# Will this change to a Trainium2 kernel pass its check?

The kernel runs 3 model parts in a row (siglip, confl, internlm) on the 8 cores of one Trainium2 chip. It is written with Tile and Bass and kept as a source tree under src/, which a build step joins into one file. The check builds it, runs it in the instruction-level simulator with the race detector on, and compares the outputs with a reference. The source before the change passes.

## The change

~~~diff
--- a/src/common/attention.py
+++ b/src/common/attention.py
@@ -52,7 +52,7 @@
 def out(nc, a, s, n, i, mix, bias, dh, rows):
     nc.vector.wait_ge(s.at_v, n + i + 1)
     nc.vector.tensor_scalar(mix(i % 2, i // 4), region(a, i, dh, rows), bias(i % 2), None, ALU.add).then_inc(s.at_x, 1)
-def run(nc, a, s, n, q, k, v, mix, bias, dh, rows, idle, ahead):
+def run(nc, a, s, n, q, k, v, mix, bias, dh, rows, idle, between):
     score(nc, a, s, n, 0, q, k)
     peak(nc, a, s, n, 0)
     power(nc, a, s, n, 0)
@@ -69,10 +69,10 @@
                 peak(nc, a, s, n, i + 2)
             turn(nc, a, s, n, i)
             keep(nc, a, s, n, i)
-        if i == COMBOS:
-            ahead()
         if i:
             weigh(nc, a, s, n, i - 1, v, dh, rows)
             if (i - 1) % 4 > 1:
                 out(nc, a, s, n, i - 1, mix, bias, dh, rows)
+        for step in between.get(i, ()):
+            step()
 
--- a/src/common/mlp.py
+++ b/src/common/mlp.py
@@ -18,12 +18,13 @@
         hooks.get(m, lambda: None)()
 def pieces(D):
     return [(u, lo, min(512, D - lo)) for u in range(2) for lo in range(0, D, 512)]
-def down(nc, a, s, h, n, D, lhs, sizes, w, ready, loaded, both, hooks, later=None):
+def steps(nc, a, s, h, n, D, lhs, sizes, w, ready, loaded, both, later=None):
     t, part, count = nc.tensor, a[f"part{h}"], len(pieces(D)) // 2
-    t.wait_ge(*loaded)
-    t.wait_ge(s.dn_act, n[1])
-    t.wait_ge(s.dn_dve, n[2])
-    for q, (u, lo, cols) in enumerate(pieces(D)):
+    def step(q, u, lo, cols):
+        if q == 0:
+            t.wait_ge(*loaded)
+            t.wait_ge(s.dn_act, n[1])
+            t.wait_ge(s.dn_dve, n[2])
         ps, dve = a.f32(2 + q % 2, cols), both and q % 2
         if q > 1:
             t.wait_ge(*((s.dn_dve, n[2] + q // 2) if dve else (s.dn_act, n[1] + (q // 2 if both else q - 1))))
@@ -36,12 +37,15 @@
         eng.wait_ge(s.dn_pe, n[0] + q + 1)
         out = part[:, u, lo : lo + cols]
         (eng.tensor_copy(out, ps) if dve else eng.copy(out, ps)).then_inc(s.dn_dve if dve else s.dn_act, 1)
+        if q % count == count - 1:
+            copies = n[1] + (q // 2 if both else q) + 1, n[2] + ((q + 1) // 2 if both else 0)
+            send = lambda: scatter(nc, a, s, h, u, D, copies)
+            send() if later is None else later.append(send)
+    return [lambda q=q, p=p: step(q, *p) for q, p in enumerate(pieces(D))]
+def down(todo, hooks):
+    for q, step in enumerate(todo):
+        step()
         hooks.get(q, lambda: None)()
-        if q % count == count - 1:
-            u and hooks.get("last", lambda: None)()
-            copies = n[1] + (q // 2 if both else q) + 1, n[2] + ((q + 1) // 2 if both else 0)
-            send = lambda u=u, copies=copies: scatter(nc, a, s, h, u, D, copies)
-            send() if later is None else later.append(send)
 def scatter(nc, a, s, h, u, D, copies):
     nc.gpsimd.wait_ge(s.dn_act, copies[0])
     nc.gpsimd.wait_ge(s.dn_dve, copies[1])
--- a/src/common/vectors.py
+++ b/src/common/vectors.py
@@ -42,8 +42,9 @@
         t.wait_ge(*load)
     for j in range(0, n, per):
         ps, k = a.f32(banks[j // per]), min(per, n - j)
-        if j // per > 1 or (j and banks[0] == banks[1]):
-            t.wait_ge(act[0], act[1] + j // per - (banks[0] != banks[1]))
+        before = [i for i in range(j // per) if banks[i] == banks[j // per]]
+        if before:
+            t.wait_ge(act[0], act[1] + before[-1] + 1)
         for i in range(k):
             x = t.matmul(ps[:, i * W : i * W + W], a["selg"][:, :], rows[:, j + i, :], start=True, stop=True, skip_group_check=True)
         x.then_inc(pe[0], 1)
--- a/src/confl/attn.py
+++ b/src/confl/attn.py
@@ -1,7 +1,7 @@
 from src.common import attention, mlp
-from src.confl import plan
+from src.confl import chain, plan
 from src.confl.config import D, DH
-def run(nc, a, s, stream, n, outs, pieces):
+def run(nc, a, s, stream, n, outs, pieces, k0):
     nc.tensor.wait_ge(s.rot_dve, 8)
     nc.tensor.wait_ge(s.rot_act, 4)
     rows = lambda hd: slice(64 * hd, 64 * hd + 64)
@@ -9,10 +9,12 @@
     k = lambda hd: a["kT"][:, 0, :]
     v = lambda c, hd: a["V"][:, c, hd * DH : hd * DH + DH]
     mix = lambda hd, h: a["mixT"][rows(hd), 0, h * 256 : h * 256 + 256]
-    out = lambda h: project(nc, a, s, stream, h, outs, tuple(x + h * y for x, y in zip(pieces, (4, 2, 2))))
-    attention.run(nc, a, s, n, q, k, v, mix, lambda hd: 0.0, DH, 64, 5, lambda: out(0))
-    out(1)
-def project(nc, a, s, stream, h, outs, pieces):
+    out = lambda h, both: project(nc, a, s, stream, h, outs, tuple(x + h * y for x, y in zip(pieces, (4, 2, 2))), both)
+    half0 = out(0, True)
+    attention.run(nc, a, s, n, q, k, v, mix, lambda hd: 0.0, DH, 64, 5, {5: half0[0:2], 6: half0[2:4]})
+    chain.collect(nc, a, s, 0, k0, 1.0)
+    mlp.down(out(1, False), {})
+def project(nc, a, s, stream, h, outs, pieces, both):
     lhs = lambda m, u: a["mixT"][:, 0, h * 256 + u * 128 : h * 256 + u * 128 + 128]
-    mlp.down(nc, a, s, h, pieces, D, lhs, [128], a["cw_o"], [(s.at_x, outs + 2 * h + 2)], stream.at(plan.WO), True, {})
+    return mlp.steps(nc, a, s, h, pieces, D, lhs, [128], a["cw_o"], [(s.at_x, outs + 2 * h + 2)], stream.at(plan.WO), both)
 
--- a/src/confl/conv.py
+++ b/src/confl/conv.py
@@ -62,5 +62,5 @@
             nc.scalar.activation(a["mixT"][:, 0, h * 256 : h * 256 + 256], a.b16(5 + h, 256), ACT.Silu, bias=vec("b_dw"), scale=vec("g_dw")).then_inc(s.cv_act, 1)
 def project(nc, a, s, stream, h, pieces, hooks):
     lhs = lambda m, u: a["mixT"][:, 0, h * 256 + u * 128 : h * 256 + u * 128 + 128]
-    mlp.down(nc, a, s, h, pieces, D, lhs, [128], a["cw_pw2"], [(s.cv_act, h + 1)], stream.at(plan.PW2), True, hooks)
+    mlp.down(mlp.steps(nc, a, s, h, pieces, D, lhs, [128], a["cw_pw2"], [(s.cv_act, h + 1)], stream.at(plan.PW2), True), hooks)
 
--- a/src/confl/ff.py
+++ b/src/confl/ff.py
@@ -8,5 +8,5 @@
 def down(nc, a, s, stream, h, f, n, pieces, load, hooks, later=None):
     lhs = lambda m, u: a[f"hid{h}"][:, m, u * 128 : u * 128 + 128]
     ready = [(s.up_act, n + m + 1) for m in range(len(FF))]
-    mlp.down(nc, a, s, h, pieces, D, lhs, FF, a[f"cw_{f}down"], ready, stream.at(load), False, hooks, later=later)
+    mlp.down(mlp.steps(nc, a, s, h, pieces, D, lhs, FF, a[f"cw_{f}down"], ready, stream.at(load), False, later), hooks)
 
--- a/src/confl/plan.py
+++ b/src/confl/plan.py
@@ -1,6 +1,7 @@
 from concourse import bass
 from src.confl.config import TAPS
-(F1UP, F1DOWN, WQ, WK, WV, WO, COS, SIN, B_F1, B_O, PW1U, PW1G, PW2, B_PW2, F2UP, F2DOWN, B_F2, NORMS) = range(15, 33)
+(F1UP, F1DOWN, WQ, WK, WV, WO, COS, SIN, B_F1, B_O, PW1U, PW1G, PW2, B_PW2, B_F2, NORMS) = range(15, 31)
+F2UP, F2DOWN = 51, 52
 ROW = {"b_f1down": (B_F1, 4), "b_o": (B_O, 5), "b_pw2": (B_PW2, 6), "b_f2down": (B_F2, 7)}
 NORM = ("f1", "a", "c", "f2", "out")
 def vectors(vec, row, ins, pid):
@@ -31,10 +32,11 @@
         put(PW1U + i, a["cw_pw1"][:, i, :, :], rows(g("w_pw1"), 8)[:, :, bass.ds(pid * 128 + 1024 * i, 128)])
     put(PW2, a["cw_pw2"][:, :, :], rows(g("w_pw2"), 1))
     row("b_pw2")
-    put(F2UP, a["cw_f2up"][:, :, :], rows(g("w_f2up"), 8))
-    put(F2DOWN, a["cw_f2down"][:, :, :], rows(g("w_f2down"), 4))
     row("b_f2down")
     for i, n in enumerate(NORM):
         for j in range(2):
             put(NORMS + 2 * i + j, a["rowL"][:, 2 * i + j, :], g(("g_", "b_")[j] + n).rearrange("(g w) -> g w", g=4))
+def load_last(nc, a, stream, ins):
+    stream.load(nc.sync, F2UP, a["cw_f2up"][:, :, :], rows(ins["confl_w_f2up"], 8))
+    stream.load(nc.sync, F2DOWN, a["cw_f2down"][:, :, :], rows(ins["confl_w_f2down"], 4))
 
--- a/src/internlm/plan.py
+++ b/src/internlm/plan.py
@@ -1,8 +1,8 @@
-FIRST = 42
-KEY = (*range(FIRST, FIRST + 6), FIRST + 7, FIRST + 15)
-VALS = (FIRST + 6, FIRST + 8, FIRST + 16, FIRST + 17)
-W = FIRST + 9
-WO = FIRST + 18
+FIRST = 40
+KEY = (*range(FIRST, FIRST + 6), FIRST + 7, FIRST + 8)
+VALS = (FIRST + 6, FIRST + 9, FIRST + 10, FIRST + 19)
+W = FIRST + 13
+WO = FIRST + 20
 KB, KQ, VB = 16, 8, 32
 def vectors(vec, row, ins):
     for t in range(2):
@@ -16,15 +16,12 @@
 def values(nc, a, stream, ins, c):
     src = ins["internlm_v_past"].rearrange("b k s e -> s (b k) e")
     stream.load(nc.sync, VALS[c], a[f"v{c}"][:, :, :], src[:, VB * c : VB * c + VB, :])
-def weights(nc, a, stream, ins):
-    lo, i = 0, W
-    for n in ("w_q", "w_k", "w_v"):
-        w = ins[f"internlm_{n}"]
+def weights(nc, a, stream, ins, which):
+    for i in which:
+        w, lo = ins[f"internlm_w_{'qkv'[i]}"], (0, 256, 384)[i]
         for t in range(2):
             out = a["iw_qkv"][:, 8 * t : 8 * t + 8, lo : lo + w.shape[1]]
-            stream.load(nc.sync, i, out, w[1024 * t : 1024 * t + 1024, :].rearrange("(p c) n -> p c n", c=8))
-            i += 1
-        lo += w.shape[1]
+            stream.load(nc.sync, W + 2 * i + t, out, w[1024 * t : 1024 * t + 1024, :].rearrange("(p c) n -> p c n", c=8))
 def last(nc, a, stream, ins):
     stream.load(nc.sync, WO, a["iw_o"][:, :, :], ins["internlm_w_o"].rearrange("(g p) n -> p g n", p=128))
 
--- a/src/prologue.py
+++ b/src/prologue.py
@@ -37,20 +37,22 @@
     wait(s.sct[1][1], 2)
     iplan.values(nc, a, stream, ins, 0)
     wait(s.sct[0][1], 3)
-    iplan.keys(nc, a, stream, ins, range(6, 7))
+    iplan.keys(nc, a, stream, ins, range(6, 8))
     wait(s.sct[1][1], 3)
     iplan.values(nc, a, stream, ins, 1)
     wait(s.gat[1], 3)
-    iplan.weights(nc, a, stream, ins)
-    iplan.keys(nc, a, stream, ins, range(7, 8))
+    iplan.values(nc, a, stream, ins, 2)
+    cplan.load_last(nc, a, stream, ins)
     wait(s.gat[1], 4)
-    iplan.values(nc, a, stream, ins, 2)
+    iplan.weights(nc, a, stream, ins, range(1))
+    wait(s.conv, 1)
+    iplan.weights(nc, a, stream, ins, range(1, 3))
     wait(s.sct[1][1], 6)
     iplan.values(nc, a, stream, ins, 3)
     iplan.last(nc, a, stream, ins)
 def columns(nc, a, s, vt, vc):
-    vectors.columns(nc, a, vt, a["rowT"], a.f32(4, vt.w), (s.vec_in3, 16 * len(vt.loads)), s.vec_pe)
-    vectors.keep(nc, a.f32(4, vt.w), a["taps"][:, :], (s.vec_pe, 3), s.vec_dve)
+    vectors.columns(nc, a, vt, a["rowT"], a.f32(0, vt.w), (s.vec_in3, 16 * len(vt.loads)), s.vec_pe)
+    vectors.keep(nc, a.f32(0, vt.w), a["taps"][:, :], (s.vec_pe, 3), s.vec_dve)
     vectors.keep(nc, a["colC"][:, 0 : vc.w], a["vecC"][:, 0 : vc.w], (s.vec_in2, 16 * len(vc.loads)), s.vec_dve)
     for eng in (nc.scalar, nc.vector):
         eng.wait_ge(s.vec_dve, 3)
--- a/src/schedule.py
+++ b/src/schedule.py
@@ -31,17 +31,17 @@
     start.run(nc, a, s, stream, S("b_q"), finish)
     sattn.run(nc, a, s, stream)
     table(nc, a, ACT.Gelu_apprx_tanh, 0)
-    schain.collect(nc, a, s, 0)
     schain.settle(nc, a, s, 0)
     own.launch(nc, a, s, 0, 0, 288)
-    nc.tensor.wait_ge(s.at_x, 4)
+    prologue.columns(nc, a, s, vt, vc)
     tables.norms(nc, a, s, stream)
+    schain.collect(nc, a, s, 1)
+    schain.settle(nc, a, s, 1)
+    own.launch(nc, a, s, 1, 0, 288)
     nc.vector.wait_ge(s.tab_act, 11)
     nc.tensor.wait_ge(s.tab_act, 11)
-    prologue.columns(nc, a, s, vt, vc)
-    schain.collect(nc, a, s, 1)
     up_bias = a["vecS"][:, vs.col["b_up"] : vs.col["b_up"] + 4], S("b_up_t")
-    sff.up(nc, a, s, stream, 0, up_bias, {0: lambda: schain.settle(nc, a, s, 1), 1: lambda: own.launch(nc, a, s, 1, 0, 288)})
+    sff.up(nc, a, s, stream, 0, up_bias, {})
     tables.expand(nc, a, s, stream, a["taps"])
     cqkv.clear(nc, a, s)
     sff.down(nc, a, s, stream, 0, {})
@@ -50,32 +50,33 @@
     table(nc, a, ACT.Silu, 1)
     tables.turn(nc, a, s)
     up1 = lambda h, hooks: ff.up(nc, a, s, stream, h, "f1", 10 + 4 * h, 2, C("b_f1up"), cplan.F1UP, hooks)
-    down1 = lambda h, hooks: ff.down(nc, a, s, stream, h, "f1", 10 + 4 * h, (24 + 4 * h, 18 + 4 * h, 6), cplan.F1DOWN, hooks)
+    down1 = lambda h, hooks: ff.down(nc, a, s, stream, h, "f1", 10 + 4 * h, (24 + 4 * h, 21 + 4 * h, 3), cplan.F1DOWN, hooks)
     up1(0, {2: lambda: take(1), 3: lambda: go(1, 1, 0)})
     down1(0, {0: lambda: out(1, 1)})
     nc.tensor.wait_ge(s.tab_dve, 3)
     key(0)
     up1(1, {1: lambda: got(0, 2, 0.5), 2: lambda: go(0, 2, 1), 3: lambda: own.launch(nc, a, s, 0, 2, 256, False)})
     down1(1, {})
-    cqkv.project(nc, a, s, stream, 0, 3, (26, 6), C1, {1: lambda: got(1, 2, 0.5), 2: lambda: go(1, 2, 1)})
+    cqkv.project(nc, a, s, stream, 0, 3, (29, 3), C1, {1: lambda: got(1, 2, 0.5), 2: lambda: go(1, 2, 1)})
     out(1, 2)
     cqkv.rotate(nc, a, s, 0)
-    cqkv.project(nc, a, s, stream, 1, 3, (26, 6), C1)
+    cqkv.project(nc, a, s, stream, 1, 3, (29, 3), C1)
     table(nc, a, ACT.Exp, 2)
     cqkv.rotate(nc, a, s, 1)
     for h in range(2):
         outputs.send(nc, s, full[0], a[f"y0_{h}"][:, :], h, s.yout0)
-    attn.run(nc, a, s, stream, 8, 4, (32, 26, 6))
+    attn.run(nc, a, s, stream, 8, 4, (32, 29, 3), 3)
     table(nc, a, ACT.Sigmoid, 3)
-    for h in range(2):
-        got(h, 3, 1.0)
-        go(h, 3, 2)
-        out(h, 3)
+    go(0, 3, 2)
+    out(0, 3)
     key(1)
-    nc.tensor.wait_ge(s.dn_act, 30)
-    nc.tensor.wait_ge(s.dn_dve, 10)
+    got(1, 3, 1.0)
+    go(1, 3, 2)
+    out(1, 3)
+    key(2)
+    nc.tensor.wait_ge(s.dn_act, 35)
+    nc.tensor.wait_ge(s.dn_dve, 5)
     conv.glu(nc, a, s, stream, 0, 4, C1)
-    key(2)
     conv.glu(nc, a, s, stream, 1, 4, C1)
     table(nc, a, ACT.Silu, 4)
     nc.tensor.wait_ge(s.kt_act, 6)
@@ -86,7 +87,7 @@
     conv.norm(nc, a, s, C1)
     nc.tensor.wait_ge(s.kt_act, 10)
     for j, h in enumerate((1, 0)):
-        conv.project(nc, a, s, stream, h, (40 + 4 * j, 30 + 2 * j, 10 + 2 * j), {})
+        conv.project(nc, a, s, stream, h, (40 + 4 * j, 35 + 2 * j, 5 + 2 * j), {})
     nc.tensor.wait_ge(s.cv_dve, 4)
     for h in (1, 0):
         got(h, 4, 1.0)
@@ -94,7 +95,7 @@
         out(h, 4)
         key(6 - h)
     up2 = lambda j, h, hooks: ff.up(nc, a, s, stream, h, "f2", 18 + 4 * j, 5, C("b_f2up"), cplan.F2UP, hooks)
-    down2 = lambda j, h, hooks, later=None: ff.down(nc, a, s, stream, h, "f2", 18 + 4 * j, (48 + 4 * j, 34 + 4 * j, 14), cplan.F2DOWN, hooks, later)
+    down2 = lambda j, h, hooks, later=None: ff.down(nc, a, s, stream, h, "f2", 18 + 4 * j, (48 + 4 * j, 39 + 4 * j, 9), cplan.F2DOWN, hooks, later)
     for t in range(2):
         iqkv.fold(nc, a, s, stream, C(f"ilm_g{t}"), t)
     up2(0, 1, {})
--- a/src/siglip/attn.py
+++ b/src/siglip/attn.py
@@ -1,5 +1,5 @@
-from src.common import attention, exchange, mlp, own, vectors
-from src.siglip import plan
+from src.common import attention, exchange, mlp
+from src.siglip import chain, plan
 from src.siglip.config import D, DH
 def run(nc, a, s, stream):
     q = lambda hd, t: a["qT"][:, hd, t * 128 : t * 128 + 128]
@@ -10,21 +10,14 @@
     for sem in (s.qk_dve, s.qk_act, s.v_act, s.v_dve):
         nc.tensor.wait_ge(sem, 2)
     nc.gpsimd.wait_ge(s.v_pe, 4)
-    nc.gpsimd.wait_ge(s.res_pe, 2)
     exchange.credit(nc, s, s.free, *(a[n][:] for n in ("recv0", "recv1", "hall0", "hall1")))
     nc.gpsimd.wait_ge(s.free, exchange.ARRIVE)
-    nc.tensor.wait_ge(s.res_act, 2)
-    attention.run(nc, a, s, 0, q, k, v, mix, bias, DH, 0, 5, lambda: project(nc, a, s, stream, 0))
-    project(nc, a, s, stream, 1)
-    loaded = [stream.at(i) for i in (plan.BO, plan.BD, plan.GM, plan.BM)]
-    vectors.spread(nc, a, (4, 7, 4, 7), a["brow"][:, 0:4, :], a["normS"], loaded, (s.tab_pe, 0), (s.tab_act, 0))
-    nc.tensor.wait_ge(s.tab_act, 4)
-    nc.vector.wait_ge(s.res_act, 2)
-    nc.vector.wait_ge(s.tab_act, 4)
-    for h in range(2):
-        own.prepare(nc, a, h, a["normS"][:, 0, :])
-def project(nc, a, s, stream, h):
+    half0 = project(nc, a, s, stream, 0, True)
+    attention.run(nc, a, s, 0, q, k, v, mix, bias, DH, 0, 5, {5: half0[0:2], 6: half0[2:4], 7: half0[4:6]})
+    chain.collect(nc, a, s, 0)
+    mlp.down(project(nc, a, s, stream, 1, False), {})
+def project(nc, a, s, stream, h, both):
     lhs = lambda m, u: a["mixT"][:, m, h * 256 + u * 128 : h * 256 + u * 128 + 128]
     ready = [(s.at_x, 2 * h + 1), (s.at_x, 2 * h + 2)]
-    mlp.down(nc, a, s, h, (6 * h, 3 * h, 3 * h), D, lhs, [128, 128], a["sw_o"], ready, stream.at(plan.WO), True, {})
+    return mlp.steps(nc, a, s, h, (6 * h, 3 * h, 3 * h), D, lhs, [128, 128], a["sw_o"], ready, stream.at(plan.WO), both)
 
--- a/src/siglip/entry.py
+++ b/src/siglip/entry.py
@@ -1,5 +1,7 @@
 from concourse import bass, mybir
+from src.common import own, vectors
 from src.common.rsqrt import rsqrt
+from src.siglip import plan
 from src.siglip.config import EPS, K, W
 ALU = mybir.AluOpType
 CUT = 5
@@ -38,17 +40,25 @@
     nc.scalar.copy(out[:, 0:CUT, :], view(0, CUT)).then_inc(s.n1_act, 1)
     nc.vector.wait_ge(s.n1_pe, 2 * t + 2)
     nc.vector.tensor_copy(out[:, CUT:K, :], view(2, K - CUT)).then_inc(s.n1_evd, 1)
+def norms(nc, a, s, stream):
+    nc.tensor.wait_ge(s.n1_act, 4)
+    nc.tensor.wait_ge(s.n1_evd, 4)
+    loaded = [stream.at(i) for i in (plan.BO, plan.BD, plan.GM, plan.BM)]
+    vectors.spread(nc, a, range(4), a["brow"][:, 0:4, :], a["normS"], loaded, (s.tab_pe, 0), (s.tab_act, 0))
 def residual_load(nc, a, s, ins, pid):
     for t in range(4):
         nc.gpsimd.dma_start(out=a["x64"][16 * t : 16 * t + 16, :], in_=ins["siglip_x"][bass.ds(pid * 16 + 128 * t, 16), :]).then_inc(s.res_in, 16)
 def residual(nc, a, s):
     nc.tensor.wait_ge(s.res_in, 64)
-    nc.tensor.wait_ge(s.qk_act, 2)
+    nc.tensor.wait_ge(s.tab_act, 4)
     for h in range(2):
-        ps, r = a.f32(5 + h, W), slice(32 * h, 32 * h + 32)
+        ps, r = a.f32(h, W), slice(32 * h, 32 * h + 32)
         for g in range(4):
             i = nc.tensor.matmul(ps[32 * g : 32 * g + 32, :], a["ident"][r, r], a["x64"][r, W * g : W * g + W], start=True, stop=True, skip_group_check=True)
         i.then_inc(s.res_pe, 1)
         nc.scalar.wait_ge(s.res_pe, h + 1)
         nc.scalar.copy(a["xown"][:, h, 0:W], ps).then_inc(s.res_act, 1)
+    nc.vector.wait_ge(s.res_act, 2)
+    for h in range(2):
+        own.prepare(nc, a, h, a["normS"][:, 0, :])
 
--- a/src/siglip/ff.py
+++ b/src/siglip/ff.py
@@ -11,5 +11,5 @@
     lhs = lambda m, u: a[f"hid{h}"][0 : FF[m], m, u * 128 : u * 128 + 128]
     ready = [(s.up_act, 5 * h + m + 1) for m in range(5)]
     nc.tensor.wait_ge(*stream.at(plan.DOWN_T))
-    mlp.down(nc, a, s, h, (12 + 6 * h, 6 + 6 * h, 6), D, lhs, FF, a["sw_down"], ready, stream.at(plan.DOWN), False, hooks)
+    mlp.down(mlp.steps(nc, a, s, h, (12 + 6 * h, 9 + 6 * h, 3), D, lhs, FF, a["sw_down"], ready, stream.at(plan.DOWN), False), hooks)
 
--- a/src/siglip/qkv.py
+++ b/src/siglip/qkv.py
@@ -10,7 +10,7 @@
         x = nc.gpsimd.memset(a[n][64:128, :, :], 0.0)
     x.then_inc(s.zero, 1)
 def fold(nc, a, s, stream):
-    t, w, ps, bias = nc.tensor, a["sw_qkv"], a.f32(0, 6), a["biasA"]
+    t, w, ps, bias = nc.tensor, a["sw_qkv"], folded(a), a["biasA"]
     t.wait_ge(s.col_act, 1)
     for i in range(3):
         t.wait_ge(*stream.at(plan.WQ + i))
@@ -19,6 +19,8 @@
             for c in range(K):
                 x = t.matmul(out, w[:, i, c, hd * DH : hd * DH + DH], bias[:, c : c + 1], start=c == 0, stop=c == K - 1, skip_group_check=True)
     x.then_inc(s.fold_pe, 1)
+def folded(a):
+    return a.bank[3][:, 256:262]
 def scale(nc, a, s, stream, i):
     nc.vector.wait_ge(s.col_act, 1)
     nc.vector.wait_ge(*stream.at(plan.WQ + i))
@@ -32,7 +34,7 @@
     x.then_inc(s.fold_k, 1)
 def biases(nc, a, s, rows):
     nc.vector.wait_ge(s.fold_pe, 1)
-    nc.vector.tensor_tensor(a["qkvb"][0:DH, :], a.f32(0, 6)[0:DH, :], rows[0:DH, 0:6], ALU.add).then_inc(s.fold_dve, 1)
+    nc.vector.tensor_tensor(a["qkvb"][0:DH, :], folded(a)[0:DH, :], rows[0:DH, 0:6], ALU.add).then_inc(s.fold_dve, 1)
 def keys(nc, a, s, h):
     t, h1, w = nc.tensor, a["h1"], a["sg_qkv"]
     t.wait_ge(s.n1_act, 2 * h + 2)
@@ -62,6 +64,7 @@
     t, h1, w = nc.tensor, a["h1"], a["sg_qkv"]
     t.wait_ge(s.fold_w, 2)
     t.wait_ge(s.fold_dve, 1)
+    t.wait_ge(s.res_act, 2)
     for u in range(4):
         ps = a.f32(u, QKV)
         for c in range(K):
--- a/src/siglip/start.py
+++ b/src/siglip/start.py
@@ -12,12 +12,13 @@
         if pair == 0:
             qkv.scale_k(nc, a, s, stream)
             finish()
+            qkv.fold(nc, a, s, stream)
         else:
             qkv.scale(nc, a, s, stream, 2)
+            qkv.biases(nc, a, s, rows)
+            entry.norms(nc, a, s, stream)
         qkv.keys(nc, a, s, pair)
-    qkv.fold(nc, a, s, stream)
-    qkv.biases(nc, a, s, rows)
+    entry.residual(nc, a, s)
     qkv.keep(nc, a, s)
     qkv.values(nc, a, s)
-    entry.residual(nc, a, s)
 
~~~

## Review

The diff reorders src/schedule.py: the columns, collect and settle calls move, and the dn_act and dn_dve counts change from 30 and 10 to 35 and 5. This look at src/schedule.py, named by the diff, asks in which order the stages are issued and what surrounds the moved calls.

~~~text
$ cat -n src/schedule.py | sed -n '1,80p'
1	from concourse import mybir
2	from src import prologue
3	from src.common import outputs, own, plan, vectors
4	from src.common.arena import Arena
5	from src.common.sems import Sems
6	from src.common.stream import Stream
7	from src.common.warm import table, warm
8	from src.confl import attn, chain, conv, ff, tables
9	from src.confl import plan as cplan
10	from src.confl import qkv as cqkv
11	from src.internlm import keys, mix, scores, spread
12	from src.internlm import qkv as iqkv
13	from src.siglip import attn as sattn
14	from src.siglip import chain as schain
15	from src.siglip import ff as sff
16	from src.siglip import start
17	ACT = mybir.ActivationFunctionType
18	BF = mybir.dt.bfloat16
19	def blocks(nc, a, s, stream, vs, vc, vt, full):
20	    S, C = (lambda n: a["vecS"][:, vs.col[n] :]), (lambda n: a["vecC"][:, vc.col[n] :])
21	    C1 = lambda n: C(n)[:, 0:1]
22	    key = lambda c: keys.chunk(nc, a, s, stream, c, (4, 7))
23	    got = lambda h, k, factor: chain.collect(nc, a, s, h, k, factor)
24	    take = lambda h: chain.handover(nc, a, s, h, 1, 288)
25	    go = lambda h, k, n: chain.settle(nc, a, s, h, k, n)
26	    out = lambda h, k: own.launch(nc, a, s, h, k, 256)
27	    def finish():
28	        vectors.keep(nc, a.f32(7, vs.w), a["vecS"][:, 0 : vs.w], (s.vec_pe, 2), s.vec_dve)
29	        for eng in (nc.scalar, nc.vector, nc.tensor):
30	            eng.wait_ge(s.vec_dve, 1)
31	    start.run(nc, a, s, stream, S("b_q"), finish)
32	    sattn.run(nc, a, s, stream)
33	    table(nc, a, ACT.Gelu_apprx_tanh, 0)
34	    schain.collect(nc, a, s, 0)
35	    schain.settle(nc, a, s, 0)
36	    own.launch(nc, a, s, 0, 0, 288)
37	    nc.tensor.wait_ge(s.at_x, 4)
38	    tables.norms(nc, a, s, stream)
39	    nc.vector.wait_ge(s.tab_act, 11)
40	    nc.tensor.wait_ge(s.tab_act, 11)
41	    prologue.columns(nc, a, s, vt, vc)
42	    schain.collect(nc, a, s, 1)
43	    up_bias = a["vecS"][:, vs.col["b_up"] : vs.col["b_up"] + 4], S("b_up_t")
44	    sff.up(nc, a, s, stream, 0, up_bias, {0: lambda: schain.settle(nc, a, s, 1), 1: lambda: own.launch(nc, a, s, 1, 0, 288)})
45	    tables.expand(nc, a, s, stream, a["taps"])
46	    cqkv.clear(nc, a, s)
47	    sff.down(nc, a, s, stream, 0, {})
48	    sff.up(nc, a, s, stream, 1, up_bias, {3: lambda: take(0), 4: lambda: go(0, 1, 0)})
49	    sff.down(nc, a, s, stream, 1, {1: lambda: out(0, 1)})
50	    table(nc, a, ACT.Silu, 1)
51	    tables.turn(nc, a, s)
52	    up1 = lambda h, hooks: ff.up(nc, a, s, stream, h, "f1", 10 + 4 * h, 2, C("b_f1up"), cplan.F1UP, hooks)
53	    down1 = lambda h, hooks: ff.down(nc, a, s, stream, h, "f1", 10 + 4 * h, (24 + 4 * h, 18 + 4 * h, 6), cplan.F1DOWN, hooks)
54	    up1(0, {2: lambda: take(1), 3: lambda: go(1, 1, 0)})
55	    down1(0, {0: lambda: out(1, 1)})
56	    nc.tensor.wait_ge(s.tab_dve, 3)
57	    key(0)
58	    up1(1, {1: lambda: got(0, 2, 0.5), 2: lambda: go(0, 2, 1), 3: lambda: own.launch(nc, a, s, 0, 2, 256, False)})
59	    down1(1, {})
60	    cqkv.project(nc, a, s, stream, 0, 3, (26, 6), C1, {1: lambda: got(1, 2, 0.5), 2: lambda: go(1, 2, 1)})
61	    out(1, 2)
62	    cqkv.rotate(nc, a, s, 0)
63	    cqkv.project(nc, a, s, stream, 1, 3, (26, 6), C1)
64	    table(nc, a, ACT.Exp, 2)
65	    cqkv.rotate(nc, a, s, 1)
66	    for h in range(2):
67	        outputs.send(nc, s, full[0], a[f"y0_{h}"][:, :], h, s.yout0)
68	    attn.run(nc, a, s, stream, 8, 4, (32, 26, 6))
69	    table(nc, a, ACT.Sigmoid, 3)
70	    for h in range(2):
71	        got(h, 3, 1.0)
72	        go(h, 3, 2)
73	        out(h, 3)
74	    key(1)
75	    nc.tensor.wait_ge(s.dn_act, 30)
76	    nc.tensor.wait_ge(s.dn_dve, 10)
77	    conv.glu(nc, a, s, stream, 0, 4, C1)
78	    key(2)
79	    conv.glu(nc, a, s, stream, 1, 4, C1)
80	    table(nc, a, ACT.Silu, 4)
~~~

The issue order is shown: old line 37 made the tensor queue wait for at_x 4 before tables.norms, and the change drops that line and puts prologue.columns first. The diff also rewrites the bank wait in src/common/vectors.py. This look, at that hunk's file, asks what spread, columns and keep wait for before they write PSUM or SBUF.

~~~text
$ cat -n src/common/vectors.py | sed -n '1,60p'
1	class Vectors:
2	    def __init__(self):
3	        self.n, self.w, self.col, self.loads, self.cuts = 0, 0, {}, [], []
4	    def add(self, name, ap, k=1, blocks=1, starts=(0,)):
5	        n = ap.shape[0]
6	        self.col[name] = self.w
7	        self.loads.append((self.n, n, ap))
8	        for b in range(blocks):
9	            m = n // blocks
10	            for c in range(k):
11	                self.cuts += [(self.w, self.n + b * m + c, m // k, k, p) for p in starts]
12	                self.w += 1
13	        self.n += n
14	class Columns:
15	    def __init__(self):
16	        self.w, self.col, self.loads = 0, {}, []
17	    def add(self, name, ap, k=1):
18	        self.col[name] = self.w
19	        self.loads.append((self.w, k, ap))
20	        self.w += k
21	def load_columns(eng, vec, tile, sem):
22	    for lo, k, ap in vec.loads:
23	        eng.dma_start(out=tile[:, lo : lo + k], in_=ap.rearrange("(p k) -> p k", k=k)).then_inc(sem, 16)
24	def load(eng, vec, row, sem):
25	    for lo, n, ap in vec.loads:
26	        eng.dma_start(out=row[:, lo : lo + n], in_=ap.rearrange("(r n) -> r n", r=1)).then_inc(sem, 16)
27	def columns(nc, a, vec, row, ps, loaded, sem, part=slice(None)):
28	    t, one = nc.tensor, a["ident"][0:1, 0:1]
29	    if not part.start:
30	        t.matmul(ps, a["ident"][:, :], a["sel"][:, 0, 16:17].broadcast_to([128, vec.w]), start=True, stop=True, skip_group_check=True)
31	    t.wait_ge(*loaded)
32	    for w, lo, n, k, p in vec.cuts[part]:
33	        x = t.matmul(ps[p : p + n, w : w + 1], row[:, lo : lo + (n - 1) * k + 1 : k], one, start=True, stop=True, skip_group_check=True)
34	    x.then_inc(sem, 1)
35	def keep(nc, ps, out, ready, sem):
36	    nc.vector.wait_ge(*ready)
37	    nc.vector.tensor_copy(out, ps).then_inc(sem, 1)
38	def spread(nc, a, banks, rows, out, loaded, pe, act):
39	    t, n, W = nc.tensor, rows.shape[1], rows.shape[2]
40	    per = 512 // W
41	    for load in loaded:
42	        t.wait_ge(*load)
43	    for j in range(0, n, per):
44	        ps, k = a.f32(banks[j // per]), min(per, n - j)
45	        if j // per > 1 or (j and banks[0] == banks[1]):
46	            t.wait_ge(act[0], act[1] + j // per - (banks[0] != banks[1]))
47	        for i in range(k):
48	            x = t.matmul(ps[:, i * W : i * W + W], a["selg"][:, :], rows[:, j + i, :], start=True, stop=True, skip_group_check=True)
49	        x.then_inc(pe[0], 1)
50	        nc.scalar.wait_ge(pe[0], pe[1] + j // per + 1)
51	        nc.scalar.copy(out[:, j : j + k, :], ps[:, 0 : k * W].rearrange("p (i w) -> p i w", i=k)).then_inc(act[0], 1)
~~~

The old spread waited on act when a bank came round again; the new form waits for the earlier use of the same bank only, so four distinct banks bring no act wait. Entry.norms uses range(4), and folded now sits in bank 3 at columns 256 to 261. This look at src/siglip/start.py, from the diff, asks what is issued between fold, biases and norms.

~~~text
$ cat -n src/siglip/start.py | sed -n '1,30p'
1	from src.siglip import entry, plan, qkv
2	def run(nc, a, s, stream, rows, finish):
3	    for pair in range(2):
4	        for j in range(2):
5	            entry.statistics(nc, a, 2 * pair + j, stream.at(plan.X0 + 2 * pair + j))
6	        entry.normalize(nc, a, s, pair)
7	        if pair == 0:
8	            qkv.scale(nc, a, s, stream, 0)
9	        for j in range(2):
10	            entry.turn(nc, a, s, 2 * pair + j)
11	            entry.keep(nc, a, s, 2 * pair + j)
12	        if pair == 0:
13	            qkv.scale_k(nc, a, s, stream)
14	            finish()
15	        else:
16	            qkv.scale(nc, a, s, stream, 2)
17	        qkv.keys(nc, a, s, pair)
18	    qkv.fold(nc, a, s, stream)
19	    qkv.biases(nc, a, s, rows)
20	    qkv.keep(nc, a, s)
21	    qkv.values(nc, a, s)
22	    entry.residual(nc, a, s)
~~~

The spread lines left open what the tensor queue waits for before bank 3 is rewritten. This look at src/siglip/entry.py, from the diff's norms hunk, asks which banks the first norm uses and which increments n1_act and n1_evd count.

~~~text
$ cat -n src/siglip/entry.py | sed -n '1,54p'
1	from concourse import bass, mybir
2	from src.common.rsqrt import rsqrt
3	from src.siglip.config import EPS, K, W
4	ALU = mybir.AluOpType
5	CUT = 5
6	def statistics(nc, a, t, loaded):
7	    v, x, st = nc.vector, a["xnat"][:, t, :], a["st1"][:, t, :, :]
8	    v.wait_ge(*loaded)
9	    for i in range(3):
10	        v.bn_stats(st[:, i, :], x[:, i * 384 : i * 384 + 384])
11	    v.drain()
12	    v.bn_aggr(a["mv1"][:, t, :], st)
13	def normalize(nc, a, s, pair):
14	    v, mv, nx = nc.vector, a["mv1"], a["nx1"][:, pair, :]
15	    v.drain()
16	    v.tensor_scalar(nx, mv[:, 2 * pair : 2 * pair + 2, 1], -1.0, -EPS, ALU.mult, ALU.add)
17	    r = rsqrt(v, nx, a["nw1"][:, pair, :, :])
18	    v.drain()
19	    for j in range(2):
20	        t = 2 * pair + j
21	        if pair:
22	            v.wait_ge(s.n1_pe, 2 * j + 2)
23	        v.tensor_scalar(a[f"xn1_{j}"][:, :], a["xnat"][:, t, :], mv[:, t, 0:1], r[:, j : j + 1], ALU.subtract, ALU.mult).then_inc(s.n1_dve, 1)
24	def turn(nc, a, s, t):
25	    p, xn = nc.tensor, a[f"xn1_{t % 2}"][:, :].rearrange("r (p c) -> r c p", c=K)
26	    p.wait_ge(s.n1_dve, t + 1)
27	    for first, last, b, sem in ((0, CUT, 0, s.n1_act), (CUT, K, 2, s.n1_evd)):
28	        if t > 1:
29	            p.wait_ge(sem, t - 1)
30	        for c in range(first, last):
31	            o = (c - first) * 128
32	            i = p.transpose(a.b16(b + t % 2)[:, o : o + 128], xn[:, c, :], a["ident"][:, :])
33	        i.then_inc(s.n1_pe, 1)
34	def keep(nc, a, s, t):
35	    out = a["h1"][:, :, t * 128 : t * 128 + 128]
36	    view = lambda b, n: a.b16(b + t % 2)[:, 0 : n * 128].rearrange("p (c t) -> p c t", c=n)
37	    nc.scalar.wait_ge(s.n1_pe, 2 * t + 1)
38	    nc.scalar.copy(out[:, 0:CUT, :], view(0, CUT)).then_inc(s.n1_act, 1)
39	    nc.vector.wait_ge(s.n1_pe, 2 * t + 2)
40	    nc.vector.tensor_copy(out[:, CUT:K, :], view(2, K - CUT)).then_inc(s.n1_evd, 1)
41	def residual_load(nc, a, s, ins, pid):
42	    for t in range(4):
43	        nc.gpsimd.dma_start(out=a["x64"][16 * t : 16 * t + 16, :], in_=ins["siglip_x"][bass.ds(pid * 16 + 128 * t, 16), :]).then_inc(s.res_in, 16)
44	def residual(nc, a, s):
45	    nc.tensor.wait_ge(s.res_in, 64)
46	    nc.tensor.wait_ge(s.qk_act, 2)
47	    for h in range(2):
48	        ps, r = a.f32(5 + h, W), slice(32 * h, 32 * h + 32)
49	        for g in range(4):
50	            i = nc.tensor.matmul(ps[32 * g : 32 * g + 32, :], a["ident"][r, r], a["x64"][r, W * g : W * g + W], start=True, stop=True, skip_group_check=True)
51	        i.then_inc(s.res_pe, 1)
52	        nc.scalar.wait_ge(s.res_pe, h + 1)
53	        nc.scalar.copy(a["xown"][:, h, 0:W], ps).then_inc(s.res_act, 1)
~~~

Entry.py shows turn using banks 0 to 3, with four chunks of 128 b16 columns at most in bank 3, and keep raising n1_evd for t=3 before the diff issues scale and biases on vector. Hazard A: norms may overwrite the fold sums before biases reads them. This look at src/siglip/qkv.py, from the fold hunk, asks what orders those two.

~~~text
$ cat -n src/siglip/qkv.py | sed -n '1,80p'
1	from concourse import mybir
2	from src.siglip import plan
3	from src.siglip.config import DH, HEADS, K, QKV, SCALE
4	ALU = mybir.AluOpType
5	ACT = mybir.ActivationFunctionType
6	BANKS = (4, 7, 5, 6)
7	def clear(nc, a, s):
8	    nc.gpsimd.wait_ge(s.vec_pe, 2)
9	    for n in ("sw_o", "qT", "kT", "mixT"):
10	        x = nc.gpsimd.memset(a[n][64:128, :, :], 0.0)
11	    x.then_inc(s.zero, 1)
12	def fold(nc, a, s, stream):
13	    t, w, ps, bias = nc.tensor, a["sw_qkv"], a.f32(0, 6), a["biasA"]
14	    t.wait_ge(s.col_act, 1)
15	    for i in range(3):
16	        t.wait_ge(*stream.at(plan.WQ + i))
17	        for hd in range(HEADS):
18	            out = ps[0:DH, 2 * i + hd : 2 * i + hd + 1]
19	            for c in range(K):
20	                x = t.matmul(out, w[:, i, c, hd * DH : hd * DH + DH], bias[:, c : c + 1], start=c == 0, stop=c == K - 1, skip_group_check=True)
21	    x.then_inc(s.fold_pe, 1)
22	def scale(nc, a, s, stream, i):
23	    nc.vector.wait_ge(s.col_act, 1)
24	    nc.vector.wait_ge(*stream.at(plan.WQ + i))
25	    gain = a["gainA"][:, :].unsqueeze(2).broadcast_to([128, K, QKV])
26	    nc.vector.tensor_tensor(a["sg_qkv"][:, i, :, :], a["sw_qkv"][:, i, :, :], gain, ALU.mult).then_inc(s.fold_w, 1)
27	def scale_k(nc, a, s, stream):
28	    nc.scalar.wait_ge(s.col_act, 1)
29	    nc.scalar.wait_ge(*stream.at(plan.WK))
30	    for c in range(K):
31	        x = nc.scalar.activation(a["sg_qkv"][:, 1, c, :], a["sw_qkv"][:, 1, c, :], ACT.Copy, scale=a["gainA"][:, c : c + 1])
32	    x.then_inc(s.fold_k, 1)
33	def biases(nc, a, s, rows):
34	    nc.vector.wait_ge(s.fold_pe, 1)
35	    nc.vector.tensor_tensor(a["qkvb"][0:DH, :], a.f32(0, 6)[0:DH, :], rows[0:DH, 0:6], ALU.add).then_inc(s.fold_dve, 1)
36	def keys(nc, a, s, h):
37	    t, h1, w = nc.tensor, a["h1"], a["sg_qkv"]
38	    t.wait_ge(s.n1_act, 2 * h + 2)
39	    t.wait_ge(s.n1_evd, 2 * h + 2)
40	    for g in range(4):
41	        i, hd = g // 2, g % 2
42	        t.wait_ge(*((s.fold_w, 1), (s.fold_k, 1))[i])
43	        ps = a.f32(BANKS[g])[0:DH, h * 256 : h * 256 + 256]
44	        for c in range(K):
45	            x = t.matmul(ps, w[:, i, c, hd * DH : hd * DH + DH], h1[:, c, h * 256 : h * 256 + 256], start=c == 0, stop=c == K - 1, skip_group_check=True)
46	        x.then_inc(s.qk_pe, 1)
47	def keep(nc, a, s):
48	    nc.vector.wait_ge(s.fold_dve, 1)
49	    for eng in (nc.vector, nc.scalar, nc.tensor):
50	        eng.wait_ge(s.zero, 1)
51	    for g in range(4):
52	        i, hd = g // 2, g % 2
53	        ps, b = a.f32(BANKS[g])[0:DH, :], a["qkvb"][0:DH, g : g + 1]
54	        if i:
55	            nc.scalar.wait_ge(s.fold_dve, 1)
56	            nc.scalar.wait_ge(s.qk_pe, 5 + g)
57	            nc.scalar.activation(a["kT"][0:DH, hd, :], ps, ACT.Identity, bias=b).then_inc(s.qk_act, 1)
58	        else:
59	            nc.vector.wait_ge(s.qk_pe, 5 + g)
60	            nc.vector.tensor_scalar(a["qT"][0:DH, hd, :], ps, b, SCALE, ALU.add, ALU.mult).then_inc(s.qk_dve, 1)
61	def values(nc, a, s):
62	    t, h1, w = nc.tensor, a["h1"], a["sg_qkv"]
63	    t.wait_ge(s.fold_w, 2)
64	    t.wait_ge(s.fold_dve, 1)
65	    for u in range(4):
66	        ps = a.f32(u, QKV)
67	        for c in range(K):
68	            x = t.matmul(ps, h1[:, c, u * 128 : u * 128 + 128], w[:, 2, c, :], start=c == 0, stop=c == K - 1)
69	        x.then_inc(s.v_pe, 1)
70	        eng, sem = ((nc.scalar, s.v_act), (nc.vector, s.v_dve))[u % 2]
71	        eng.wait_ge(s.v_pe, u + 1)
72	        (eng.tensor_copy if u % 2 else eng.copy)(a["V"][:, u, 0:QKV], ps).then_inc(sem, 1)
~~~

Qkv.py shows that biases on vector waits for fold_pe, while on the tensor queue only values waits for fold_dve among the lines read, and values comes after norms. Hazard A now turns on other fold_dve waits and on the row width of brow. This grep over src asks for the complete list of fold_dve, brow and normS lines.

~~~text
$ grep -rnE 'fold_dve|fold_pe|"brow"|"normS"|brow|normS' src
src/common/plan.py:18:                ("vecC", F, 128, 96), ("taps", F, 128, 17), ("brow", BF, 4, 8, 288), ("qkvb", F, 128, 6), ("biasL", BF, 128, 4, 256))
src/common/plan.py:44:    yield chain(86272, 94464, ("normS", BF, 128, 4, 288), ("normL", BF, 128, 8, 256))
src/common/sems.py:6:cv_act sent kt_pe kt_act il_pe il_dve il_act il_sq fold_dve il_fold
src/common/sems.py:7:fold_pe fold_w fold_k hand_pe y_dve""".split()
src/confl/tables.py:38:    vectors.spread(nc, a, (7, 7), a["brow"][:, 4:8, 0:256], a["biasL"], (), (s.tab_pe, 9), (s.tab_act, 9))
src/confl/plan.py:20:    row = lambda n: put(ROW[n][0], a["brow"][:, ROW[n][1], 0:256], g(n).rearrange("(g w) -> g w", g=4))
src/siglip/chain.py:8:    own.normalize(nc, a, s, h, 0, W, EPS, a["normS"][:, 2, :], a["normS"][:, 3, :])
src/siglip/chain.py:9:    own.prepare(nc, a, h, a["normS"][:, 1, :])
src/siglip/attn.py:20:    vectors.spread(nc, a, (4, 7, 4, 7), a["brow"][:, 0:4, :], a["normS"], loaded, (s.tab_pe, 0), (s.tab_act, 0))
src/siglip/attn.py:25:        own.prepare(nc, a, h, a["normS"][:, 0, :])
src/siglip/plan.py:29:        put(i, a["brow"][:, i - BO, :], g(n).rearrange("(g w) -> g w", g=4))
src/siglip/qkv.py:21:    x.then_inc(s.fold_pe, 1)
src/siglip/qkv.py:34:    nc.vector.wait_ge(s.fold_pe, 1)
src/siglip/qkv.py:35:    nc.vector.tensor_tensor(a["qkvb"][0:DH, :], a.f32(0, 6)[0:DH, :], rows[0:DH, 0:6], ALU.add).then_inc(s.fold_dve, 1)
src/siglip/qkv.py:48:    nc.vector.wait_ge(s.fold_dve, 1)
src/siglip/qkv.py:55:            nc.scalar.wait_ge(s.fold_dve, 1)
src/siglip/qkv.py:64:    t.wait_ge(s.fold_dve, 1)
~~~

The width of brow and the meaning of bank, f32 and b16 decide whether norms reaches columns 256 to 261 of bank 3. This grep over src, for the arena accessors the diff's folded and norms use, asks where bank, f32 and b16 are defined and with what sizes.

~~~text
$ grep -rnE 'def f32|def b16|bank|^(W|D|K|DH|QKV|HEADS|SCALE|EPS)\b|^\(?[A-Z, ]*\bW\b.*=|psum|PSUM' src
src/internlm/mix.py:23:    for n, bank in enumerate((0, 1, 2, 3)):
src/internlm/mix.py:26:            x = t.matmul(a.f32(bank), a["mixI"][:, g * 128 : g * 128 + 128], a["iw_o"][:, g, cols], start=g == 0, stop=g == 1)
src/internlm/mix.py:30:        (eng.tensor_copy if n % 2 else eng.copy)(part[:, cols], a.f32(bank)).then_inc(sem, 1)
src/internlm/config.py:2:K = 8
src/internlm/config.py:3:SCALE, EPS = 0.088388348, 1e-06
src/internlm/plan.py:4:W = FIRST + 9
src/internlm/scores.py:31:    return a.bank[1][:, 256:258]
src/internlm/qkv.py:26:    for m, (bank, lo) in enumerate(OUT):
src/internlm/qkv.py:29:            x = t.matmul(a.bank[bank][:, lo : lo + B], w, tokens.tile(a["hall1"], c, 1), start=c == 0, stop=c == K - 1)
src/internlm/keys.py:3:def chunk(nc, a, s, stream, c, banks):
src/internlm/keys.py:8:        ps, n = a.b16(banks[i]), 2 * c + i
src/internlm/keys.py:17:        src = a.b16(banks[i]).rearrange("p (r b q) -> p b q r", r=GROUP, b=plan.KB)
src/common/warm.py:1:def warm(nc, a, n, bank):
src/common/warm.py:4:        nc.tensor.matmul(a.f32(bank), a["ident"][:, :], zeros, start=True, stop=True, skip_group_check=True)
src/common/arena.py:12:        self.bank = [nc.alloc_psum_tensor(f"bank{i}", [128, 512], F32) for i in range(BANKS)]
src/common/arena.py:19:    def listed(self, names, banks, without=()):
src/common/arena.py:21:        return [self.t[n][(slice(None),) * len(self.t[n].shape)] for n in names] + [self.bank[b][:, :] for b in banks]
src/common/arena.py:24:    def f32(self, i, n=512):
src/common/arena.py:25:        return self.bank[i][:, 0:n]
src/common/arena.py:26:    def b16(self, i, n=1024):
src/common/arena.py:27:        return self.bank[i][:, :].bitcast(BF16)[:, 0:n]
src/common/vectors.py:38:def spread(nc, a, banks, rows, out, loaded, pe, act):
src/common/vectors.py:44:        ps, k = a.f32(banks[j // per]), min(per, n - j)
src/common/vectors.py:45:        if j // per > 1 or (j and banks[0] == banks[1]):
src/common/vectors.py:46:            t.wait_ge(act[0], act[1] + j // per - (banks[0] != banks[1]))
src/common/attention.py:44:    return a.bank[PV[i // 4][i % 2]][lo : lo + dh, 0:256]
src/confl/config.py:1:D, K, W = 1024, 8, 256
src/confl/config.py:2:DH, HEADS = 64, 2
src/confl/config.py:3:SCALE, EPS = 0.125, 1e-05
src/siglip/config.py:1:D, K, W = 1152, 9, 288
src/siglip/config.py:2:DH, HEADS, QKV = 72, 2, 144
src/siglip/config.py:3:SCALE, EPS = 0.11785113, 1e-06
~~~

The greps show brow with rows of 288, banks of 512 F32 columns in arena.py, and no tensor wait on fold_dve other than line 64 of qkv.py. Hazard B: normS, in the chain from 86272 that also holds normL, is now written in the first norm. This look at src/common/plan.py asks who else lies in those bytes.

~~~text
$ cat -n src/common/plan.py | sed -n '1,75p'
1	from concourse import mybir
2	BF, F = mybir.dt.bfloat16, mybir.dt.float32
3	SLAB = 208896
4	def chain(o, end, *items):
5	    out = {}
6	    for name, dtype, *shape in items:
7	        n = 4 if dtype == F else 2
8	        for s in shape[1:]:
9	            n *= s
10	        out[name] = (o, shape, dtype)
11	        o += -(-n // 32) * 32
12	    assert o <= end, (items[0][0], o, end)
13	    return out
14	def constants():
15	    yield chain(0, 2176, ("ident", BF, 128, 128), ("sel", BF, 128, 2, 32), ("gsum", F, 128, 128), ("selg", BF, 4, 128),
16	                ("perm", BF, 128, 128), ("fold", F, 128, 32), ("ident32", F, 128, 128), ("junk", F, 128, 8), ("ones", F, 128, 1))
17	    yield chain(2176, 11072, ("biasA", BF, 128, 9), ("gainA", F, 128, 9), ("colC", BF, 128, 96), ("vecS", F, 128, 64),
18	                ("vecC", F, 128, 96), ("taps", F, 128, 17), ("brow", BF, 4, 8, 288), ("qkvb", F, 128, 6), ("biasL", BF, 128, 4, 256))
19	def owner():
20	    both = lambda name, dtype, n: ((name + "0", dtype, 128, n), (name + "1", dtype, 128, n))
21	    yield chain(11072, 22528, ("xown", F, 128, 2, 288), *both("xn", BF, 288), *both("tmp", F, 288), ("normO", BF, 128, 2, 256),
22	                *both("hsend", BF, 288), ("st", F, 128, 2, 6), ("mv", F, 128, 2, 2), ("tot", F, 128, 2, 4), ("nw", F, 128, 2, 2, 4),
23	                *both("y0_", BF, 288), *both("y1_", BF, 256), ("y2", BF, 128, 256))
24	def exchange():
25	    both = lambda name, *shape: ((name + "0", BF, *shape), (name + "1", BF, *shape))
26	    yield chain(22528, 55296, *both("hall", 128, 8, 288), *both("part", 128, 2, 1152), *both("recv", 128, 2, 1152), *both("hid", 128, 5, 256))
27	    yield chain(22528, 50176, ("h1", BF, 128, 9, 512), ("xnat", BF, 128, 4, 1152), ("xn1_0", BF, 128, 1152), ("xn1_1", BF, 128, 1152),
28	                ("st1", F, 128, 4, 3, 6), ("mv1", F, 128, 4, 2), ("nx1", F, 128, 2, 2), ("nw1", F, 128, 2, 2, 2), ("x64", BF, 64, 1152))
29	    yield chain(50176, 55296, ("y2all", BF, 128, 8, 256))
30	def scratch():
31	    yield chain(55296, 67776, ("qT", BF, 128, 2, 512), ("kT", BF, 128, 2, 512), ("V", BF, 128, 4, 144), ("P", BF, 128, 3, 512),
32	                ("PT", BF, 128, 2, 512), ("mixT", BF, 128, 2, 512), ("sm", F, 128, 4, 4))
33	    yield chain(55296, 67776, ("rowS", BF, 1, 5632))
34	    yield chain(67776, 86272, ("cs", BF, 128, 2, 4, 32), ("cexp", BF, 128, 8, 128), ("cosT", BF, 128, 512), ("sinT", BF, 128, 512),
35	                ("swap", BF, 128, 128), ("diag", BF, 128, 15, 128), ("uT", BF, 128, 526), ("qraw", BF, 128, 512), ("kraw", BF, 128, 512),
36	                ("vraw", BF, 128, 2, 256), ("rt", F, 128, 2, 256), ("sig", F, 128, 2, 256), ("cst", F, 128, 4, 6), ("cmv", F, 128, 4, 2),
37	                ("csq", F, 128, 2, 4), ("ctot", F, 128, 2, 4), ("cstall", F, 128, 8, 8), ("cn", BF, 128, 4, 128))
38	    yield chain(68288, 70336, ("inverse", BF, 128, 3, 128))
39	    yield chain(77536, 86272, ("rowL", BF, 4, 10, 256))
40	    yield chain(67776, 86272, ("it1", F, 128, 256), ("it2", F, 128, 128), ("rot", F, 128, 128), ("prod", F, 128, 256), ("vT", BF, 128, 128),
41	                ("vN", BF, 128, 128), ("qI", BF, 128, 128, 2), ("sT", F, 128, 256), ("im", F, 128, 4), ("isum", F, 128, 8),
42	                ("iP", F, 128, 2, 128), ("iPb", BF, 128, 2, 128), ("idiag", BF, 128, 2, 128), ("iPT", BF, 128, 128, 2), ("mixI", BF, 128, 256))
43	def weights():
44	    yield chain(86272, 94464, ("normS", BF, 128, 4, 288), ("normL", BF, 128, 8, 256))
45	    yield chain(94880, 128480, ("sw_qkv", BF, 128, 3, 9, 144), ("sw_o", BF, 128, 2, 1152), ("sw_up", BF, 128, 9, 538), ("sw_down", BF, 128, 5, 1152))
46	    yield chain(94464, 102656, ("v0", BF, 128, 32, 128))
47	    yield chain(102656, 110848, ("v1", BF, 128, 32, 128))
48	    yield chain(112096, 128480, ("v2", BF, 128, 32, 128), ("v3", BF, 128, 32, 128))
49	    yield chain(128480, 175584, ("cw_f1up", BF, 128, 8, 512), ("cw_f1down", BF, 128, 4, 1024), ("cw_qkv", BF, 128, 3, 8, 128), ("cw_o", BF, 128, 1, 1024),
50	                ("cw_pw1", BF, 128, 2, 8, 128), ("cw_pw2", BF, 128, 1, 1024), ("cw_f2up", BF, 128, 8, 512), ("cw_f2down", BF, 128, 4, 1024))
51	    yield chain(128480, 144864, ("iw_qkv", BF, 128, 16, 512))
52	    yield chain(144864, 153056, ("iw_o", BF, 128, 2, 2048))
53	    yield chain(175584, SLAB, ("kTc", BF, 128, 128, 128))
54	    yield chain(191968, 208352, ("rowT", BF, 1, 2048), ("sg_qkv", BF, 128, 3, 9, 144))
55	def tables():
56	    for part in (constants, owner, exchange, scratch, weights):
57	        yield from part()
~~~

Still open is whether anything besides the kernel's semaphores orders biases and norms. This look at src/common/arena.py, where the grep showed alloc_psum_tensor at line 12 and listed at line 19, asks whether banks are plain tensors with manual semaphores or tracked tiles.

~~~text
$ cat -n src/common/arena.py | sed -n '1,40p'
1	import math
2	from concourse import mybir
3	BF16, F32 = mybir.dt.bfloat16, mybir.dt.float32
4	SIZE = {BF16: 2, F32: 4}
5	BANKS = 8
6	class Arena:
7	    def __init__(self, nc, nbytes):
8	        self.nc = nc
9	        slab = nc.alloc_sbuf_tensor("arena", [128, nbytes], mybir.dt.uint8)
10	        self.base, self.nbytes = nc.lookup_mloc(slab).addr, nbytes
11	        self.t = {}
12	        self.bank = [nc.alloc_psum_tensor(f"bank{i}", [128, 512], F32) for i in range(BANKS)]
13	    def place(self, table):
14	        for name, (offset, shape, dtype) in table.items():
15	            need = math.prod(shape[1:]) * SIZE[dtype]
16	            assert offset % 32 == 0 and offset + need <= self.nbytes, (name, offset, need)
17	            assert name not in self.t, name
18	            self.t[name] = self.nc.alloc_sbuf_tensor_at(name, shape, dtype, offset=self.base + offset)
19	    def listed(self, names, banks, without=()):
20	        names = [n for n in self.t if n not in without] if names is None else names.split()
21	        return [self.t[n][(slice(None),) * len(self.t[n].shape)] for n in names] + [self.bank[b][:, :] for b in banks]
22	    def __getitem__(self, name):
23	        return self.t[name]
24	    def f32(self, i, n=512):
25	        return self.bank[i][:, 0:n]
26	    def b16(self, i, n=1024):
27	        return self.bank[i][:, :].bitcast(BF16)[:, 0:n]
~~~

The loads of plan.BO, BD, GM and BM come before the spread, so a gate on them could order norms after biases. This look at src/prologue.py, from the diff's wait hunk, asks what the sync queue waits for before and after those loads.

~~~text
$ cat -n src/prologue.py | sed -n '1,60p'
1	from src.common import consts, vectors
2	from src.common.exchange import ARRIVE
3	from src.confl import plan as cplan
4	from src.internlm import plan as iplan
5	from src.siglip import entry, qkv
6	from src.siglip import plan as splan
7	def first(nc, a, s, stream, ins, vs, vc, vt):
8	    splan.vectors(vs, ins)
9	    vectors.load(nc.scalar, vs, a["rowS"], s.vec_in)
10	    splan.load(nc, a, stream, ins)
11	    consts.make(nc, a, s)
12	    nc.sync.wait_ge(*stream.at(splan.WV))
13	    splan.load_rest(nc, a, s, stream, ins)
14	    pid = nc.sync.partition_id()
15	    cplan.load(nc, a, stream, ins, pid)
16	    cplan.vectors(vc, vt, ins, pid)
17	    iplan.vectors(vc, vt, ins)
18	    vectors.load(nc.sync, vt, a["rowT"], s.vec_in3)
19	    vectors.load_columns(nc.sync, vc, a["colC"], s.vec_in2)
20	    nc.tensor.wait_ge(s.con_dve, 1)
21	    ps, loaded = a.f32(7, vs.w), (s.vec_in, 16 * len(vs.loads))
22	    vectors.columns(nc, a, vs, a["rowS"], ps, loaded, s.vec_pe, slice(0, 18))
23	    nc.scalar.wait_ge(s.vec_pe, 1)
24	    nc.scalar.copy(a["biasA"][:, :], ps[:, 0:9])
25	    nc.scalar.copy(a["gainA"][:, :], ps[:, 9:18]).then_inc(s.col_act, 1)
26	    qkv.clear(nc, a, s)
27	    entry.residual_load(nc, a, s, ins, nc.gpsimd.partition_id())
28	    nc.tensor.wait_ge(s.col_act, 1)
29	    vectors.columns(nc, a, vs, a["rowS"], ps, loaded, s.vec_pe, slice(18, None))
30	def later(nc, a, s, stream, ins):
31	    wait = lambda sem, n: nc.sync.wait_ge(sem, ARRIVE * n)
32	    wait(s.gat[0], 1)
33	    iplan.keys(nc, a, stream, ins, range(3))
34	    wait(s.sct[0][1], 2)
35	    nc.sync.wait_ge(s.vec_pe, 3)
36	    iplan.keys(nc, a, stream, ins, range(3, 6))
37	    wait(s.sct[1][1], 2)
38	    iplan.values(nc, a, stream, ins, 0)
39	    wait(s.sct[0][1], 3)
40	    iplan.keys(nc, a, stream, ins, range(6, 7))
41	    wait(s.sct[1][1], 3)
42	    iplan.values(nc, a, stream, ins, 1)
43	    wait(s.gat[1], 3)
44	    iplan.weights(nc, a, stream, ins)
45	    iplan.keys(nc, a, stream, ins, range(7, 8))
46	    wait(s.gat[1], 4)
47	    iplan.values(nc, a, stream, ins, 2)
48	    wait(s.sct[1][1], 6)
49	    iplan.values(nc, a, stream, ins, 3)
50	    iplan.last(nc, a, stream, ins)
51	def columns(nc, a, s, vt, vc):
52	    vectors.columns(nc, a, vt, a["rowT"], a.f32(4, vt.w), (s.vec_in3, 16 * len(vt.loads)), s.vec_pe)
53	    vectors.keep(nc, a.f32(4, vt.w), a["taps"][:, :], (s.vec_pe, 3), s.vec_dve)
54	    vectors.keep(nc, a["colC"][:, 0 : vc.w], a["vecC"][:, 0 : vc.w], (s.vec_in2, 16 * len(vc.loads)), s.vec_dve)
55	    for eng in (nc.scalar, nc.vector):
56	        eng.wait_ge(s.vec_dve, 3)
~~~

Prologue lines 12 and 13 issue load_rest after WV on sync; arena.py places banks with alloc_psum_tensor. Hazard A: no order seen between biases and the rewrite of bank 3. Hazard B looks closed in the listed chains. This look at src/siglip/plan.py, where the grep showed brow at line 29, asks which semaphores gate those loads.

~~~text
$ cat -n src/siglip/plan.py | sed -n '1,50p'
1	from src.siglip.config import DH
2	X0, X1, X2, X3, WQ, WK, WV, UP, DOWN, DOWN_T, WO, BO, BD, GM, BM = range(15)
3	def vectors(vec, ins):
4	    g = lambda n: ins[f"siglip_{n}"]
5	    for n in ("b_a", "g_a"):
6	        vec.add(n, g(n), 9)
7	    for n in ("b_q", "b_k", "b_v"):
8	        vec.add(n, g(n), 1, 2)
9	    vec.add("b_up", g("b_up")[0:512], 4)
10	    vec.add("b_up_t", g("b_up")[512:538])
11	def rows(w, k):
12	    return w.rearrange("(p c) n -> p c n", c=k)
13	def load(nc, a, stream, ins):
14	    g = lambda n: ins[f"siglip_{n}"]
15	    x = g("x").rearrange("(t p) n -> p t n", p=128)
16	    for t in range(4):
17	        stream.load(nc.sync, X0 + t, a["xnat"][:, t, :], x[:, t, :])
18	    for i, n in enumerate(("w_q", "w_k", "w_v")):
19	        stream.load(nc.sync, WQ + i, a["sw_qkv"][:, i, :, :], rows(g(n), 9))
20	def load_rest(nc, a, s, stream, ins):
21	    g = lambda n: ins[f"siglip_{n}"]
22	    put = lambda i, out, in_: stream.load(nc.sync, i, out, in_)
23	    put(UP, a["sw_up"][:, :, :], rows(g("w_up"), 9))
24	    put(DOWN, a["sw_down"][:, 0:4, :], rows(g("w_down")[0:512, :], 4))
25	    put(DOWN_T, a["sw_down"][0:26, 4, :], g("w_down")[512:538, :])
26	    nc.sync.wait_ge(s.zero, 1)
27	    put(WO, a["sw_o"][0:DH, :, :], g("w_o").rearrange("(h p) n -> p h n", p=DH))
28	    for i, n in ((BO, "b_o"), (BD, "b_down"), (GM, "g_m"), (BM, "b_m")):
29	        put(i, a["brow"][:, i - BO, :], g(n).rearrange("(g w) -> g w", g=4))
~~~

Hazard C: projection steps now run inside attention on banks 2 and 3 at i of 5, 6 and 7 in siglip, before attention has ended. This look at src/common/attention.py, from the diff's between hunk, asks which banks attention writes and reads then, and which waits guard them.

~~~text
$ cat -n src/common/attention.py | sed -n '1,78p'
1	from concourse import mybir
2	from src.common.warm import warm
3	ALU = mybir.AluOpType
4	ACT = mybir.ActivationFunctionType
5	AX = mybir.AxisListType
6	COMBOS = 8
7	PV = ((2, 3), (4, 7))
8	def score(nc, a, s, n, i, q, k):
9	    if n + i > 1:
10	        nc.tensor.wait_ge(s.at_e, n + i - 1)
11	    nc.tensor.matmul(a.f32(i % 2), q(i % 2, i // 2), k(i % 2), start=True, stop=True).then_inc(s.at_s, 1)
12	def peak(nc, a, s, n, i):
13	    nc.vector.wait_ge(s.at_s, n + i + 1)
14	    nc.vector.tensor_reduce(a["sm"][:, i % 4, 0:1], a.f32(i % 2), AX.X, ALU.max, negate=True).then_inc(s.at_m, 1)
15	def power(nc, a, s, n, i):
16	    sm = a["sm"][:, i % 4, :]
17	    nc.scalar.wait_ge(s.at_m, n + i + 1)
18	    if n + i > 2:
19	        nc.scalar.wait_ge(s.at_t, n + i - 2)
20	    nc.scalar.activation(a["P"][:, i % 3, :], a.f32(i % 2), ACT.Exp, bias=sm[:, 0:1], accum_out=sm[:, 1:2]).then_inc(s.at_e, 1)
21	def scale(nc, a, s, n, i):
22	    v, sm = nc.vector, a["sm"][:, i % 4, :]
23	    v.wait_ge(s.at_e, n + i + 1)
24	    v.reciprocal(sm[:, 2:3], sm[:, 1:2])
25	    v.drain()
26	    if n + i > 2:
27	        v.wait_ge(s.at_t, n + i - 2)
28	    v.tensor_scalar(a["inverse"][:, i % 3, :], a["ident"][:, :], sm[:, 2:3], None, ALU.mult).then_inc(s.at_p, 1)
29	def turn(nc, a, s, n, i):
30	    t, P, ps = nc.tensor, a["P"][:, i % 3, :], a.f32(5 + i % 2)
31	    t.wait_ge(s.at_p, n + i + 1)
32	    if n + i > 1:
33	        t.wait_ge(s.at_c, n + i - 1)
34	    for c in range(4):
35	        x = t.matmul(ps[:, c * 128 : c * 128 + 128], P[:, c * 128 : c * 128 + 128], a["inverse"][:, i % 3, :], start=True, stop=True, skip_group_check=True)
36	    x.then_inc(s.at_t, 1)
37	def keep(nc, a, s, n, i):
38	    nc.scalar.wait_ge(s.at_t, n + i + 1)
39	    if n + i > 1:
40	        nc.scalar.wait_ge(s.at_v, n + i - 1)
41	    nc.scalar.copy(a["PT"][:, i % 2, :], a.f32(5 + i % 2)).then_inc(s.at_c, 1)
42	def region(a, i, dh, rows):
43	    lo = rows * (i % 2)
44	    return a.bank[PV[i // 4][i % 2]][lo : lo + dh, 0:256]
45	def weigh(nc, a, s, n, i, v, dh, rows):
46	    nc.tensor.wait_ge(s.at_c, n + i + 1)
47	    c0 = (i // 2 % 2) * 128
48	    po = region(a, i, dh, rows)[:, c0 : c0 + 128]
49	    for c in range(4):
50	        x = nc.tensor.matmul(po, v(c, i % 2), a["PT"][:, i % 2, c * 128 : c * 128 + 128], start=c == 0, stop=c == 3, skip_group_check=True)
51	    x.then_inc(s.at_v, 1)
52	def out(nc, a, s, n, i, mix, bias, dh, rows):
53	    nc.vector.wait_ge(s.at_v, n + i + 1)
54	    nc.vector.tensor_scalar(mix(i % 2, i // 4), region(a, i, dh, rows), bias(i % 2), None, ALU.add).then_inc(s.at_x, 1)
55	def run(nc, a, s, n, q, k, v, mix, bias, dh, rows, idle, ahead):
56	    score(nc, a, s, n, 0, q, k)
57	    peak(nc, a, s, n, 0)
58	    power(nc, a, s, n, 0)
59	    score(nc, a, s, n, 1, q, k)
60	    peak(nc, a, s, n, 1)
61	    warm(nc, a, idle, PV[0][0])
62	    for i in range(COMBOS + 1):
63	        if i < COMBOS:
64	            if i + 1 < COMBOS:
65	                power(nc, a, s, n, i + 1)
66	            scale(nc, a, s, n, i)
67	            if i + 2 < COMBOS:
68	                score(nc, a, s, n, i + 2, q, k)
69	                peak(nc, a, s, n, i + 2)
70	            turn(nc, a, s, n, i)
71	            keep(nc, a, s, n, i)
72	        if i == COMBOS:
73	            ahead()
74	        if i:
75	            weigh(nc, a, s, n, i - 1, v, dh, rows)
76	            if (i - 1) % 4 > 1:
77	                out(nc, a, s, n, i - 1, mix, bias, dh, rows)
~~~

The loads of brow wait for s.zero at line 26 of src/siglip/plan.py, not for fold_dve, so they do not order norms after biases. Attention lines 7 and 72 to 77 show banks 2 and 3 read out for i of 2 and 3, before the first step waits for at_x. Hazard A stays unguarded; does the check report it as a data race?

## Verdict

1. The change moves fold's sums to bank 3, columns 256 to 261, and issues biases (vector), then norms (tensor), before the second keys.
2. Before, fold used bank 0, values waited for fold_dve (qkv.py line 64), and norms ran after attention on banks 4 and 7.
3. Now norms spreads four rows over banks 0 to 3. W is 288 and per is 512 // 288 = 1, so the fourth matmul writes columns 0 to 287 of bank 3, including 256 to 261, on all 128 partitions. In bank 3 turn (entry.py lines 27 to 32) stays below column 256: 4 chunks of 128 b16.
4. Norms waits for n1_act 4, n1_evd 4 and the brow loads. On vector, keep raises n1_evd to 4, then scale and biases follow, so that count does not cover biases' read. Distinct banks bring no act wait. The loads are gated by zero (siglip/plan.py line 26). The tensor wait on fold_dve is in values, after norms. This hazard should fire: biases' read and the spread's write are unordered.
5. normS shares no bytes in the chains of common/plan.py. In siglip, steps on banks 2 and 3 inside attention follow at_x 2, raised by out for i of 2 and 3. Residual precedes values on tensor, so v_pe 4 covers x64's read before credit.
6. Still open: internals of chain, own and tables, and the later gates on sync. They weigh less.

Forecast: data race.

## The check

~~~text
tile_stack_siglip_confl_internlm.py: 41 modules, 1446 lines
E   concourse.bass_interp.WorkerRaceCondition: Worker process crashed during simulation: 1 (exit code 1), 2 (exit code 1), 3 (exit code 1), 4 (exit code 1), 5 (exit code 1), 6 (exit code 1), 7 (exit code 1), 8 (exit code 1)
E   Worker 1 raised bass_rust.PsumBankConflict: PSUM bank conflict (core 0): DVE READ(bank3) and the earlier PE WRITE(bank3) both use PSUM bank 3, partitions 0-31, and nothing orders them: the earlier instruction is PE instruction #160 and engine DVE is only synchronized with PE instructions through #156. Two engines may not access one 2048-byte PSUM bank within the same 32-partition quadrant at the same time, reads included and whether or not their bytes overlap (here partitions 0-127 on PE and 0-71 on DVE): the bank is one single-ported RAM per partition and the hardware does not arbitrate. On trn2 the NEFF runs to completion and NRT reports TRAINIUM_NC_ERROR_TYPE_PSUM_COLLISION (NRT_EXEC_COMPLETED_WITH_ERR, code 1004), a colliding read can return corrupted data and a colliding Activation or DVE write is mostly dropped; measured for every pairing of a PE write, an Activation read or write and a DVE read or write in one block, clean across quadrants and across banks. Order the two with a semaphore wait, or put them on different banks. (neuron-cc's scheduler fences such pairs, in a p
E   Prior Instruction I-685 :  PE Matmult out=[dt.float32@bank3_set:[[512, 128], [1, 288]]] in=[dt.bfloat16@timed_kernel/brow_109_set+864:[[2304, 4], [1, 288]], dt.bfloat16@timed_kernel/selg_97_set:[[128, 4], [1, 128]]] start_tensor_calc=True stop_tensor_calc=True tile_size=(32, 128) tile_position=(0, 0)  update:S[tab_pe]++1 layer=timed_kernel
E   Current Instruction I-669 : DVE TensorTensor wait:S[fold_pe]>=1 out=[dt.float32@timed_kernel/qkvb_110_set:[[6, 72], [1, 6]]] in=[dt.float32@bank3_set+256:[[512, 72], [1, 6]], dt.float32@timed_kernel/vecS_106_set+18:[[64, 72], [1, 6]]] op=AluOpType.add  update:S[fold_dve]++1 layer=timed_kernel
E   Prior WRITE AP: PhysicalAccessPattern(ap=[[512, 128], [1, 288]], offset=0, dtype=dt.float32, dynamic_ap_info=None, memref='bank3', memsetref='bank3_set', shape_register=None, bass_ap=None)
E   Current READ AP: PhysicalAccessPattern(ap=[[512, 72], [1, 6]], offset=256, dtype=dt.float32, dynamic_ap_info=None, memref='bank3', memsetref='bank3_set', shape_register=None, bass_ap=None)
E   Prior Instruction Traceback:
E     File "test_sim_stack_siglip_confl_internlm.py", line 1161, in test_tile_stack_siglip_confl_internlm
E       _rtest()
E     File "test_sim_stack_siglip_confl_internlm.py", line 867, in test_tile_stack_siglip_confl_internlm
E       _ret = tile_stack_siglip_confl_internlm_kernel(tc, ins, outs)
E     File "src/main.py:6, in tile_stack_siglip_confl_internlm_kernel
E       schedule__run(tc, ins, outs)
E     File "src/schedule.py:149, in schedule__run
E       schedule__blocks(nc, a, s, stream, vs, vc, vt, full)
E     File "src/schedule.py:31, in schedule__blocks
E       siglip_start__run(nc, a, s, stream, S("b_q"), finish)
E     File "src/siglip/start.py:19, in siglip_start__run
E       siglip_entry__norms(nc, a, s, stream)
E     File "src/siglip/entry.py:47, in siglip_entry__norms
E       common_vectors__spread(nc, a, range(4), a["brow"][:, 0:4, :], a["normS"], loaded, (s.tab_pe, 0), (s.tab_act, 0))
E     File "src/common/vectors.py:49, in common_vectors__spread
E       x = t.matmul(ps[:, i * W : i * W + W], a["selg"][:, :], rows[:, j + i, :], start=True, stop=True, skip_group_check=True)
E   Current Instruction Traceback:
E     File "test_sim_stack_siglip_confl_internlm.py", line 1161, in test_tile_stack_siglip_confl_internlm
E       _rtest()
E     File "test_sim_stack_siglip_confl_internlm.py", line 867, in test_tile_stack_siglip_confl_internlm
E       _ret = tile_stack_siglip_confl_internlm_kernel(tc, ins, outs)
E     File "src/main.py:6, in tile_stack_siglip_confl_internlm_kernel
E       schedule__run(tc, ins, outs)
E     File "src/schedule.py:149, in schedule__run
E       schedule__blocks(nc, a, s, stream, vs, vc, vt, full)
E     File "src/schedule.py:31, in schedule__blocks
E       siglip_start__run(nc, a, s, stream, S("b_q"), finish)
E     File "src/siglip/start.py:18, in siglip_start__run
E       siglip_qkv__biases(nc, a, s, rows)
E     File "src/siglip/qkv.py:37, in siglip_qkv__biases
E       nc.vector.tensor_tensor(a["qkvb"][0:siglip_config__DH, :], siglip_qkv__folded(a)[0:siglip_config__DH, :], rows[0:siglip_config__DH, 0:6], siglip_qkv__ALU.add).then_inc(s.fold_dve, 1)
E   (The other workers' errors are in this exception's `raised`, and on stderr.)
1 failed
~~~

## Finding the cause

The check reports a PSUM bank conflict: biases' DVE read and the spread's PE write of bank 3 are unordered, and the conflict counts per bank and quadrant even without byte overlap. A cure may move the fourth row to another bank. This grep over src asks which lines raise or wait for tab_act and tab_pe and use other spread banks.

~~~text
$ grep -rnE 'tab_act|tab_pe|vectors\.spread|res_act|res_pe' src
src/schedule.py:41:    nc.vector.wait_ge(s.tab_act, 11)
src/schedule.py:42:    nc.tensor.wait_ge(s.tab_act, 11)
src/common/sems.py:4:v_act v_dve res_pe res_act vec_in cst_dve vec_pe vec_dve rot_pe rot_dve
src/common/sems.py:5:rot_act tab_pe tab_dve tab_act glu_pe glu_act glu_dve cv_pe cv_dve cv_tr
src/confl/tables.py:28:    x.then_inc(s.tab_pe, 1)
src/confl/tables.py:29:    v.wait_ge(s.tab_pe, 12)
src/confl/tables.py:35:    vectors.spread(nc, a, (4, 7, 4, 7), a["rowL"][:, 0:8, :], a["normL"], loaded, (s.tab_pe, 4), (s.tab_act, 4))
src/confl/tables.py:36:    nc.tensor.wait_ge(s.tab_act, 8)
src/confl/tables.py:37:    vectors.spread(nc, a, (4,), a["rowL"][:, 8:10, :], a["normO"], (), (s.tab_pe, 8), (s.tab_act, 8))
src/confl/tables.py:38:    vectors.spread(nc, a, (7, 7), a["brow"][:, 4:8, 0:256], a["biasL"], (), (s.tab_pe, 9), (s.tab_act, 9))
src/siglip/qkv.py:67:    t.wait_ge(s.res_act, 2)
src/siglip/entry.py:47:    vectors.spread(nc, a, range(4), a["brow"][:, 0:4, :], a["normS"], loaded, (s.tab_pe, 0), (s.tab_act, 0))
src/siglip/entry.py:53:    nc.tensor.wait_ge(s.tab_act, 4)
src/siglip/entry.py:58:        i.then_inc(s.res_pe, 1)
src/siglip/entry.py:59:        nc.scalar.wait_ge(s.res_pe, h + 1)
src/siglip/entry.py:60:        nc.scalar.copy(a["xown"][:, h, 0:W], ps).then_inc(s.res_act, 1)
src/siglip/entry.py:61:    nc.vector.wait_ge(s.res_act, 2)
~~~

The grep shows siglip's spread raising tab_act from 0 to 4, and tables.py counting on from 4, so the counts as they stand fit four rows in four steps. A return to bank 0 for the fourth row keeps that and lets the bank wait in spread apply. Does the check pass when norms leaves bank 3 alone?

The message names the DVE read of bank 3 in biases (src/siglip/qkv.py line 37) and the PE write of bank 3 by spread's matmul (src/common/vectors.py line 49), called from norms at src/siglip/entry.py line 47. The change put the fold sums in bank 3 and gave norms range(4), so its fourth row of 288 columns lands on columns 256 to 261 of the same bank. The tensor queue waits for n1_act 4, n1_evd 4 and the loads; vector raises n1_evd to 4 before scale and biases, so PE can write while, or before, biases reads. The tensor wait on fold_dve sits in values, after norms. The range(4) argument set it off; banks 0, 1, 2, 0 avoid bank 3 at no wait on vector.

~~~diff
--- a/src/siglip/entry.py
+++ b/src/siglip/entry.py
@@ -44,7 +44,7 @@
     nc.tensor.wait_ge(s.n1_act, 4)
     nc.tensor.wait_ge(s.n1_evd, 4)
     loaded = [stream.at(i) for i in (plan.BO, plan.BD, plan.GM, plan.BM)]
-    vectors.spread(nc, a, range(4), a["brow"][:, 0:4, :], a["normS"], loaded, (s.tab_pe, 0), (s.tab_act, 0))
+    vectors.spread(nc, a, (0, 1, 2, 0), a["brow"][:, 0:4, :], a["normS"], loaded, (s.tab_pe, 0), (s.tab_act, 0))
 def residual_load(nc, a, s, ins, pid):
     for t in range(4):
         nc.gpsimd.dma_start(out=a["x64"][16 * t : 16 * t + 16, :], in_=ins["siglip_x"][bass.ds(pid * 16 + 128 * t, 16), :]).then_inc(s.res_in, 16)
~~~

The conflict on bank 3 should go away: the fourth row waits for tab_act 1 and reuses bank 0 after its copy, and values, which waits for fold_dve, is the next tensor stage to write bank 3. The check likely passes, since the counts that were read agree.

~~~text
tile_stack_siglip_confl_internlm.py: 41 modules, 1446 lines
Relative error of output 0 in the simulator: 3.649e-03
Relative error of output 1 in the simulator: 4.975e-03
Relative error of output 2 in the simulator: 6.490e-03
1 passed
~~~

## Why

The change put the fold sums in bank 3, columns 256 to 261, and norms (src/siglip/entry.py) spread four rows over range(4), so the fourth matmul wrote columns 0 to 287 of bank 3. Norms waited on tensor for n1_act 4, n1_evd 4 and the brow loads; on vector, biases came after the keep that raised n1_evd to 4. The check reported a PsumBankConflict between that PE write and biases' DVE read; with banks (0, 1, 2, 0) as the single edit it passed. That edit removed shared bank and byte overlap together and brought a tab_act 1 wait, so the runs do not separate these. In the failing version, the next tensor stage issued after biases to write the fold sums' bank was norms, without a fold_dve wait; in the source before and the passing version it was values, which waited for fold_dve.

Read before the verdict: src/schedule.py:1-80, src/common/vectors.py:1-60, src/siglip/start.py:1-30, src/siglip/entry.py:1-54, src/siglip/qkv.py:1-80, src/common/plan.py:1-75, src/common/arena.py:1-40, src/prologue.py:1-60, src/siglip/plan.py:1-50, src/common/attention.py:1-78.
